# Will this change to a Trainium2 kernel pass its check?

The kernel runs 3 model parts in a row (eva02, sana, gemma270) on the 8 cores of one Trainium2 chip. It is written with Tile and Bass and kept as a source tree under src/, which a build step joins into one file. The check builds it, runs it in the instruction-level simulator with the race detector on, and compares the outputs with a reference. The source before the change passes.

## The change

~~~diff
--- a/src/common/env.py
+++ b/src/common/env.py
@@ -17,7 +17,7 @@
         self.rows = RowBias(tc, arena, "rows", "rows", 0, 2496, [
             ("e_b_down", 0, 0, e("b_down")), ("s_b_mdown", 0, 1344, s("b_mdown")), ("e_b_up", 32, 0, e("b_up")), ("s_b_v", 32, 1344, s("b_v")),
             ("e_b_o", 64, 0, e("b_o")), ("s_b_o", 64, 1344, s("b_o")), ("e_b_gate", 96, 0, e("b_gate")), ("s_b_k", 96, 1344, s("b_k"))])
-        self.expanded = None
+        self.expanded = self.h2 = self.normed = None
         self.sems, self.norms = {}, {n: scratch(arena, n, 4160 + 256 * i) for i, n in enumerate(NORMS)}
     def sem(self, name):
         if name not in self.sems:
--- a/src/eva02/attention.py
+++ b/src/eva02/attention.py
@@ -12,28 +12,30 @@
     pr.finish((K, 1))
     pr.turn((Q, 0))
     env.stream.pump(s, 14, after=(s.pe, pr.last))
-    pr.matmuls((V, 0), range(6))
+    pr.matmuls((V, 0), range(2))
     pr.turn((K, 1))
-    pr.finish((V, 0), range(6, 8))
-    pr.matmuls((Q, 1), range(4))
-    for u in ((K, 0), (K, 1), (Q, 0)):
+    pr.matmuls((V, 0), range(2, 5))
+    for u in ((K, 0), (Q, 0)):
         s.pe.wait(*pr.turned[u])
     mx.unit(0, 0, 0, [pr.read[K, 1]])
-    mx.unit(0, 1, 1, [pr.read[V, 0], pr.read[Q, 0]])
+    pr.finish((V, 0), range(5, 8))
+    mx.unit(1, 0, 1, [pr.read[V, 0], pr.read[Q, 0]])
+    pr.matmuls((Q, 1), range(4))
+    mx.unit(2, 0, 0)
     pr.finish((Q, 1), range(4, 8))
-    mx.unit(1, 0, 0)
-    pr.matmuls((V, 1), range(4))
+    mx.unit(3, 0, 1)
+    pr.matmuls((V, 1), range(3))
     pr.turn((Q, 1), on_pool=True)
-    mx.unit(1, 1, 1)
-    pr.finish((V, 1), range(4, 8))
+    s.pe.wait(*pr.turned[K, 1])
+    mx.unit(0, 1, 0)
+    pr.finish((V, 1), range(3, 8))
     env.stream.give(s, pr.load, pr.last)
     cache.load_values(env, s, t, s.pe, pr.last)
-    mx.unit(2, 0, 0)
+    mx.unit(1, 1, 1)
     pr.values(0, 6, pr.free[6])
-    mx.unit(2, 1, 1)
+    mx.unit(2, 1, 0)
     pr.values(1, 4, [pr.read[V, 1], pr.read[Q, 1]])
     s.pe.wait(*pr.free[7][0])
-    mx.unit(3, 0, 0)
     warm(7, 3)
     mx.unit(3, 1, 1)
     warm(7, 8)
@@ -57,7 +59,7 @@
     warm(7, 2)
     mix.divide(0, 2, end, on_act=False)
     end = mix.chunk(1, 3, rows, between=lambda r: warm(7, 3) if r == 1 else None)
-    warm(0, 8)
+    warm(0, 12)
     for i in range(2):
         s.hold_all([mix.s_read[i][0], (s.pe, s.pe.n)], env.arena.pairs[i])
     mix.divide(1, 3, end, on_act=True)
--- a/src/eva02/gate.py
+++ b/src/eva02/gate.py
@@ -1,11 +1,14 @@
 from src.common.ops import FN, MULT
 ORDER = (((0, 0), 2), ((0, 1), 3), ((1, 0), 0), ((1, 1), 1), ((0, 2), 2), ((1, 2), 3))
-def run(env, s, t):
+def products(env, s, t, loads, first, last):
     nc, ar, c = env.nc, env.arena, env.consts
-    a = s.act.sig(nc.scalar.copy(t["x2"][:], ar.pairs[0][:, :]))
-    s.hold(s.act, a, t["x2"])
-    loads, silu, hid, read, last = {}, {}, {}, {0: [(s.act, a)]}, {}
-    for n, ((tile, j), pair) in enumerate(ORDER):
+    silu, hid, read = {}, {}, {}
+    if first == 0:
+        s.act.wait(*env.normed)
+        a = s.act.sig(nc.scalar.copy(t["x2"][:], ar.pairs[0][:, :]))
+        s.hold(s.act, a, t["x2"], ar.pairs[0])
+    for n in range(first, last):
+        (tile, j), pair = ORDER[n]
         src, banks, done = t[("h2T", "h2T_par")[tile]], (2 * pair, 2 * pair + 1), []
         if j not in loads:
             loads[j] = [env.stream.take(s) for _ in range(2)]
@@ -15,13 +18,15 @@
             env.rows.open(c.ones, ar.bank(banks[i])[:, 0:448], ("e_b_gate", "e_b_up")[i], slice(j * 448, j * 448 + 448))
         for i in range(2):
             for k in range(8):
+                if first == 0:
+                    s.pe.wait(*env.h2[k])
                 v = nc.tensor.matmul(ar.bank(banks[i])[:, 0:448], src[:, k, :], loads[j][i][1][:, k, :], start=False, stop=k == 7)
             done.append(s.pe.sig(v))
             if tile:
                 env.stream.give(s, loads[j][i][0], done[i])
         out = t["hid"][:, tile, j * 448:j * 448 + 448]
         s.act.wait(s.pe, done[0])
-        if n > 2:
+        if n - 3 in hid:
             s.act.wait(s.dve, hid[n - 3])
         silu[n] = s.act.sig(nc.scalar.activation(out=t["silu"][:, n % 3], in_=ar.bank(banks[0])[:, 0:448], func=FN.Silu))
         s.dve.wait(s.pe, done[1])
@@ -29,11 +34,12 @@
         hid[n] = s.dve.sig(nc.vector.tensor_tensor(out=out, in0=ar.bank(banks[1])[:, 0:448], in1=t["silu"][:, n % 3], op=MULT))
         s.dve.wait(s.dve, hid[n])
         stat = s.dve.sig(nc.vector.bn_stats(out=t["stat"][:, tile, 6 * j:6 * j + 6], in_=out))
-        read[pair] = last[pair] = [(s.act, silu[n]), (s.dve, hid[n])]
-    for pair, readers in last.items():
-        for r in readers:
-            s.hold(*r, ar.pairs[pair])
-    s.hold(s.dve, stat, t["stat"], t["hid"])
-    nc.scalar.preload_act_table_set("abs_reciprocal_sqrt_and_small")
-    s.uses(t["h2T"], t["h2T_par"], t["silu"], c.half, env.rows.tile)
+        read[pair] = [(s.act, silu[n]), (s.dve, hid[n])]
+    for pair, readers in read.items():
+        s.hold_all(readers, ar.pairs[pair])
+    s.hold(s.dve, stat, t["stat"], t["hid"], t["silu"])
+def rest(env, s, t, loads):
+    products(env, s, t, loads, 2, 6)
+    env.nc.scalar.preload_act_table_set("abs_reciprocal_sqrt_and_small")
+    s.uses(t["h2T"], t["h2T_par"], env.consts.half, env.rows.tile)
 
--- a/src/eva02/hidden.py
+++ b/src/eva02/hidden.py
@@ -31,7 +31,7 @@
 def down_partner(env, s, t):
     nc, ar = env.nc, env.arena
     m, ready = scalars(env, s, t)
-    spin(nc, s, ar, 6, env.consts.ident, t["h2T"][:].rearrange("p a b -> p (a b)")[:, 0:512], 14, [])
+    spin(nc, s, ar, 6, env.consts.ident, t["h2T"][:].rearrange("p a b -> p (a b)")[:, 0:512], 7, [])
     par = turned(env, s, t, 1, m[1], ready[1], [4, 5], [], (s.act, s.dve))
     par.pair(0)
     par.pair(1)
--- a/src/eva02/layer.py
+++ b/src/eva02/layer.py
@@ -11,11 +11,11 @@
     ex.swap("mix", t["own"][:], t["mix"][:])
     env.stream.settle()
     with section("e_out") as s:
-        mlp_in.run(env, s, t)
+        loads = mlp_in.run(env, s, t)
     ex.to_partner("h_mlp", t["h2T_par"][:], t["h2T"][:])
     env.stream.settle()
     with section("e_gate") as s:
-        gate.run(env, s, t)
+        gate.rest(env, s, t, loads)
     ex.to_partner("stats", t["stat_par"][:], t["stat"][:])
     env.stream.settle()
     with section("e_down") as s:
--- a/src/eva02/mlp_in.py
+++ b/src/eva02/mlp_in.py
@@ -1,6 +1,7 @@
 from src.common.norm import RowNorm
 from src.common.turn import Turner
 from src.common.warm import spin
+from src.eva02.gate import products
 def open_residual(env, s, t):
     nc, ar, c = env.nc, env.arena, env.consts
     env.rows.wait(s)
@@ -36,10 +37,13 @@
     got = Turner(nc, s, ar, env.consts.ident, tiles, [2, 3, 6, 7], lanes=(s.act, s.dve)).all()
     for i, x in enumerate(got[1::2]):
         s.hold(*x, t["h2T"], ar.pairs[(1, 1, 3, 3)[i]])
-    s.hold(*q[3], pair)
+    env.h2, env.normed = got, q[3]
     nc.scalar.preload_act_table_set("silu_and_others")
 def run(env, s, t):
     open_residual(env, s, t)
     second_norm(env, s, t, out_projection(env, s, t))
+    loads = {}
+    products(env, s, t, loads, 0, 2)
     s.uses(t["own"], t["x_own"], t["xh_m"], env.consts.half, env.vec_a.cols, env.rows.tile)
+    return loads
 
--- a/src/eva02/own_norm.py
+++ b/src/eva02/own_norm.py
@@ -1,6 +1,6 @@
 import concourse.bass as bass
 from src.common.norm import RowNorm
-from src.common.ops import ADD
+from src.common.ops import ADD, MULT
 from src.common.warm import spin
 def loads(env, s, t, g):
     nc, c = env.nc, env.consts
@@ -56,11 +56,9 @@
     turn(1)
     statistics(3)
     env.vec_n.transpose(s, c.ident, ready, 7)
-    gains(env, s, t, 0, 2)
     turn(2)
-    gains(env, s, t, 2, 4)
     turn(3)
-    gains(env, s, t, 4, 8)
+    gains(env, s, t)
     done = biases(env, s, t)
     table(env, s, t, 0)
     table(env, s, t, 1)
@@ -80,12 +78,12 @@
     s.dve.wait(s.pe, p)
     s.uses(t["bias16"], env.stream.slot(0))
     return s.dve.sig(nc.vector.tensor_tensor(out=t["bias"][:], in0=ar.bank(6)[:, 0:3], in1=v.cols[:, 16:19], op=ADD))
-def gains(env, s, t, k0, k1):
+def gains(env, s, t):
     nc, v, w = env.nc, env.vec_n, env.stream.peek(0)
-    s.act.wait_dma(*env.stream.landed(0))
-    s.act.wait(s.dve, v.ready)
-    for k in range(k0, k1):
-        s.act.sig(nc.scalar.mul(t["w_gain"][:, :, k, :], w[:, :, k, :], v.cols[:, k:k + 1]))
+    s.dve.wait_dma(*env.stream.landed(0))
+    s.dve.wait(s.dve, v.ready)
+    for k in range(8):
+        s.dve.sig(nc.vector.tensor_scalar(out=t["w_gain"][:, :, k, :], in0=w[:, :, k, :], scalar1=v.cols[:, k:k + 1], scalar2=None, op0=MULT))
 def expand(env, s, t):
     nc = env.nc
     s.pool.wait_dma(env.sem("angles"), 64)
--- a/src/sana/layer.py
+++ b/src/sana/layer.py
@@ -11,9 +11,16 @@
     mx = attend.mix(env, s, t, q, bd)
     norm = mlp.out_projection(env, s, t, mx)
     free = cache.turn_keys(env, s, t, 3, [0, 1, 2])
-    mlp.second_norm(env, s, t, norm, free)
+    h2 = mlp.second_norm(env, s, t, norm, free)
+    mlp.keep_residual(env, s, t)
+    env.nc.scalar.preload_act_table_set("gelu_apprx_tanh_and_others")
+    up = []
+    own = mlp.up(env, s, t, 0, t["h2T_s"], up, (0, 1, 2), [], False, h2)
+    s.hold(*own[7], env.arena.pairs[0])
+    s.hold(*own[11], env.arena.pairs[1], t["hidT_s"])
     s.uses(*(t[n] for n in ("xh_s", "hT_s", "every", "qT", "bd", "mix_s", "mixT", "rden", "y")))
     s.uses(env.consts.half, env.vec_b.cols, env.rows.tile)
+    return up
 def enter_section(env, t, ex, loads):
     with env.lanes.section("s_enter") as s:
         enter.run(env, s, t, hidden.down_own(env, s, t, loads))
@@ -21,27 +28,25 @@
     env.stream.settle()
 def attention_section(env, t, ex):
     with env.lanes.section("s_attention") as s:
-        attention(env, s, t)
+        up = attention(env, s, t)
     ex.to_partner("h2_s", t["h2T_s_par"][:], t["h2T_s"][:])
     env.stream.settle()
-def mlp_sections(env, t, ex):
+    return up
+def mlp_sections(env, t, ex, up):
     section, nc = env.lanes.section, env.nc
     with section("s_up") as s:
-        nc.scalar.preload_act_table_set("gelu_apprx_tanh_and_others")
-        up, down, x3 = [], [], mlp.keep_residual(env, s, t)
-        own = mlp.up(env, s, t, 0, t["h2T_s"], up, (0, 1, 2), [], False)
-        par = mlp.up(env, s, t, 1, t["h2T_s_par"], up, (3, 4, 5), [x3[2]], True)
-        done = mlp.down(env, s, t, 1, down, (6, 7, 0), par, False, [own[3]])
+        down = []
+        par = mlp.up(env, s, t, 1, t["h2T_s_par"], up, (4, 5, 6), [], True)
+        done = mlp.down(env, s, t, 1, down, (7, 0, 1), par, False, [])
         for n in range(3):
             cols, lane = slice(n * 384, n * 384 + 384), (s.dve, s.act, s.dve)[n]
             lane.wait(s.pe, done[n])
-            src = env.arena.bank((6, 7, 0)[n])[:, 0:384]
+            src = env.arena.bank((7, 0, 1)[n])[:, 0:384]
             v = lane.sig(nc.scalar.copy(t["part_s"][:, cols], src) if lane is s.act else nc.vector.tensor_copy(t["part_s"][:, cols], src))
             s.hold(lane, v, t["part_s"], env.arena.pairs[3], env.arena.pairs[0])
         nc.scalar.preload_act_table_set("abs_reciprocal_sqrt_and_small")
-        s.hold(*own[11], env.arena.pairs[1], env.arena.pairs[0])
-        s.hold(*par[11], env.arena.pairs[1], env.arena.pairs[2], t["hidT_s"])
-        s.uses(t["h2T_s"], t["h2T_s_par"], env.vec_b.cols)
+        s.hold(*par[11], env.arena.pairs[2], env.arena.pairs[3], t["hidT_s"])
+        s.uses(t["h2T_s_par"], env.vec_b.cols)
     ex.to_partner("part_s", t["part_s_in"][:], t["part_s"][:])
     env.stream.settle()
     with section("s_down") as s:
--- a/src/sana/mlp.py
+++ b/src/sana/mlp.py
@@ -22,20 +22,23 @@
     q = [norm.apply(xh[:, n * 384:n * 384 + 384], ar.bank(5 + n)[:, 0:384]) for n in range(3)]
     tiles = [(xh[:, k * 128:k * 128 + 128], q[k // 3], v("s_g_m", k), v("s_b_m", k), t["h2T_s"][:, k, :]) for k in range(9)]
     got = Turner(nc, s, ar, env.consts.ident, tiles, [3, 4, 0, 1, 2], free, lanes=(s.act, s.dve)).all()
-    s.hold(*q[2], ar.pairs[2], ar.pairs[3])
     for i, bank in enumerate((3, 4, 0, 1, 2)):
         s.hold(*got[min(2 * i + 1, 8)], ar.pairs[bank // 2], t["h2T_s"])
+    s.act.wait(*q[2])
+    return got
 def keep_residual(env, s, t):
     out = []
     for n in range(3):
         out.append((s.act, s.act.sig(env.nc.scalar.copy(t["x3"][:, n * 384:n * 384 + 384], env.arena.bank(5 + n)[:, 0:384]))))
-    s.hold(*out[2], t["x3"])
+    s.hold(*out[2], t["x3"], env.arena.pairs[2], env.arena.pairs[3])
     return out
-def up(env, s, t, tile, src, loads, banks, free, give):
+def up(env, s, t, tile, src, loads, banks, free, give, ready=()):
     nc, ar, v, got, width = env.nc, env.arena, env.vec_b, [], lambda m: 128 if m < 11 else 32
     for w in free:
         s.pe.wait(*w)
     for k in range(9):
+        for x in ready[k:k + 1]:
+            s.pe.wait(*x)
         if k % 2 == 0 and len(loads) < 5:
             loads.append(env.stream.take(s))
         w = loads[k // 2][1][:, k % 2]
--- a/src/schedule.py
+++ b/src/schedule.py
@@ -33,9 +33,9 @@
         ex = exchange.Exchange(env.tc, cc)
         sana_layer.enter_section(env, t, ex, eva02_layer.run(env, t, ex))
         y0.send(ex)
-        sana_layer.attention_section(env, t, ex)
+        up = sana_layer.attention_section(env, t, ex)
         y0.store(ex)
-        sana_layer.mlp_sections(env, t, ex)
+        sana_layer.mlp_sections(env, t, ex, up)
         y1.send(ex)
         y1.store(ex)
         gemma_layer.attention_section(env, t, ex)
~~~

## Review

The change moves the first gate products into section e_out, moves the first sana up projection into s_attention, and moves w_gain to the vector engine. Which files make up src/, and where do the arena, the sections and the stream lie?

~~~text
$ wc -l src/*
    1 src/NAME
  206 src/build.py
   26 src/common/arena.py
   30 src/common/consts.py
   25 src/common/env.py
   39 src/common/exchange.py
   48 src/common/lanes.py
   28 src/common/norm.py
    6 src/common/ops.py
   13 src/common/outputs.py
   16 src/common/rowbias.py
   73 src/common/stream.py
   31 src/common/turn.py
   34 src/common/vectors.py
    7 src/common/warm.py
   65 src/eva02/attention.py
   38 src/eva02/gate.py
   84 src/eva02/hidden.py
   26 src/eva02/layer.py
   13 src/eva02/loads.py
   77 src/eva02/mixing.py
   44 src/eva02/mlp_in.py
  102 src/eva02/own_norm.py
   39 src/eva02/plan.py
   59 src/eva02/project.py
   41 src/eva02/scores.py
   62 src/gemma270/attend.py
   27 src/gemma270/cache.py
   29 src/gemma270/hand.py
   28 src/gemma270/layer.py
   28 src/gemma270/leave.py
   12 src/gemma270/loads.py
   68 src/gemma270/mlp.py
   26 src/gemma270/plan.py
   49 src/gemma270/project.py
   16 src/gemma270/rms.py
   17 src/main.py
   76 src/sana/attend.py
   79 src/sana/enter.py
   62 src/sana/layer.py
   12 src/sana/loads.py
   73 src/sana/mlp.py
   21 src/sana/plan.py
   42 src/schedule.py
 1898 total
~~~

The listing shows the arena, lanes and stream under src/common. How does lanes.py define sig, wait, hold, hold_all and uses, and what happens at a section's end?

~~~text
$ cat -n src/common/lanes.py | sed -n '1,48p'
1	from contextlib import contextmanager
2	class Lane:
3	    def __init__(self, eng, sem):
4	        self.eng, self.sem, self.n, self.seen = eng, sem, 0, {}
5	    def sig(self, inst):
6	        inst.then_inc(self.sem, 1)
7	        self.n += 1
8	        return self.n
9	    def wait(self, other, n):
10	        if n > self.seen.get(id(other), 0):
11	            self.seen[id(other)] = n
12	            self.eng.wait_ge(other.sem, n)
13	    def wait_dma(self, sem, n):
14	        self.eng.wait_ge(sem, n)
15	class Section:
16	    def __init__(self, nc, sems):
17	        self.pe, self.act, self.dve, self.pool = (
18	            Lane(e, s) for e, s in zip((nc.tensor, nc.scalar, nc.vector, nc.gpsimd), sems)
19	        )
20	        self.done, self.all, self.late, self.norm_read = {}, [], [], {}
21	    def hold(self, lane, n, *tensors):
22	        self.done.setdefault((lane.sem, n), []).extend(t[:] for t in tensors)
23	    def hold_all(self, waits, *tensors):
24	        for w in waits:
25	            self.hold(*w, *tensors)
26	    def uses(self, *tensors):
27	        self.all.extend(tensors)
28	    def close(self):
29	        for tensor, given in self.late:
30	            if not given():
31	                self.hold(self.pe, self.pe.n, tensor)
32	        lanes = [x for x in (self.pe, self.act, self.dve, self.pool) if x.n]
33	        for x in lanes:
34	            self.hold(x, x.n, *self.all)
35	        return self.done
36	class Lanes:
37	    def __init__(self, tc):
38	        self.tc = tc
39	        self.sets = [[tc.alloc_semaphore(f"{e}{i}") for e in ("pe", "act", "dve", "pool")] for i in range(2)]
40	        self.turn = 0
41	    @contextmanager
42	    def section(self, name):
43	        s = Section(self.tc.nc, self.sets[self.turn])
44	        self.turn ^= 1
45	        done = {}
46	        with self.tc.tile_critical(name=name, done=done):
47	            yield s
48	            done.update(s.close())
~~~

Lane.wait on lanes.py line 9 skips counts already seen, and close on lines 28-35 attaches the tensors of uses to the last count of each lane; the lanes start at zero each section. Hazard A: e_out writes silu, hid and stat early; which waits, holds and PSUM banks does mlp_in.py use ahead of them?

~~~text
$ cat -n src/eva02/mlp_in.py | sed -n '1,44p'
1	from src.common.norm import RowNorm
2	from src.common.turn import Turner
3	from src.common.warm import spin
4	def open_residual(env, s, t):
5	    nc, ar, c = env.nc, env.arena, env.consts
6	    env.rows.wait(s)
7	    s.pe.wait_dma(env.sem("x_own"), 16)
8	    env.vec_a.transpose(s, c.ident, 0, 7)
9	    env.vec_b.transpose(s, c.ident, 0, 6)
10	    for ch in range(2):
11	        c5 = slice(ch * 512, ch * 512 + 512)
12	        env.rows.open(c.ones, ar.bank(ch), "e_b_o", c5)
13	        nc.tensor.matmul(ar.bank(ch), c.ident, t["x_own"][:, c5], start=False, stop=False)
14	    spin(nc, s, ar, 2, c.ident, t["x_own"][:, 0:512], 6, [])
15	def out_projection(env, s, t):
16	    nc, ar = env.nc, env.arena
17	    norm = RowNorm(env, s, "e_m", 1e-6)
18	    loads = [env.stream.take(s) for _ in range(3)]
19	    for ch in range(2):
20	        c5 = slice(ch * 512, ch * 512 + 512)
21	        for k in range(8):
22	            v = nc.tensor.matmul(ar.bank(ch), t["own"][:, k, :], loads[k // 3][1][:, k % 3, c5], start=False, stop=k == 7)
23	        p = s.pe.sig(v)
24	        norm.chunk(ar.bank(ch), (s.pe, p))
25	    for n, _ in loads:
26	        env.stream.give(s, n, p)
27	    norm.finish()
28	    spin(nc, s, ar, 2, env.consts.ident, t["own"][:].rearrange("p a b -> p (a b)")[:, 0:512], 8, [])
29	    return norm
30	def second_norm(env, s, t, norm):
31	    s.act.wait(s.dve, env.vec_a.ready)
32	    s.dve.wait(s.dve, env.vec_a.ready)
33	    nc, ar, xh, v, pair = env.nc, env.arena, t["xh_m"], env.vec_a, env.arena.pairs[0]
34	    q = [norm.apply(xh[:, i * 256:i * 256 + 256], pair[:, i * 256:i * 256 + 256]) for i in range(4)]
35	    tiles = [(xh[:, k * 128:k * 128 + 128], q[k // 2], v("e_g_m", k), v("e_b_m", k), t["h2T"][:, k, :]) for k in range(8)]
36	    got = Turner(nc, s, ar, env.consts.ident, tiles, [2, 3, 6, 7], lanes=(s.act, s.dve)).all()
37	    for i, x in enumerate(got[1::2]):
38	        s.hold(*x, t["h2T"], ar.pairs[(1, 1, 3, 3)[i]])
39	    s.hold(*q[3], pair)
40	    nc.scalar.preload_act_table_set("silu_and_others")
41	def run(env, s, t):
42	    open_residual(env, s, t)
43	    second_norm(env, s, t, out_projection(env, s, t))
44	    s.uses(t["own"], t["x_own"], t["xh_m"], env.consts.half, env.vec_a.cols, env.rows.tile)
~~~

Hazard B: bank pairs 2 and 3 are reused in e_out by the gate products; what does the current gate.py do with pairs, order and waits?

~~~text
$ cat -n src/eva02/gate.py | sed -n '1,38p'
1	from src.common.ops import FN, MULT
2	ORDER = (((0, 0), 2), ((0, 1), 3), ((1, 0), 0), ((1, 1), 1), ((0, 2), 2), ((1, 2), 3))
3	def run(env, s, t):
4	    nc, ar, c = env.nc, env.arena, env.consts
5	    a = s.act.sig(nc.scalar.copy(t["x2"][:], ar.pairs[0][:, :]))
6	    s.hold(s.act, a, t["x2"])
7	    loads, silu, hid, read, last = {}, {}, {}, {0: [(s.act, a)]}, {}
8	    for n, ((tile, j), pair) in enumerate(ORDER):
9	        src, banks, done = t[("h2T", "h2T_par")[tile]], (2 * pair, 2 * pair + 1), []
10	        if j not in loads:
11	            loads[j] = [env.stream.take(s) for _ in range(2)]
12	        for w in read.get(pair, []):
13	            s.pe.wait(*w)
14	        for i in range(2):
15	            env.rows.open(c.ones, ar.bank(banks[i])[:, 0:448], ("e_b_gate", "e_b_up")[i], slice(j * 448, j * 448 + 448))
16	        for i in range(2):
17	            for k in range(8):
18	                v = nc.tensor.matmul(ar.bank(banks[i])[:, 0:448], src[:, k, :], loads[j][i][1][:, k, :], start=False, stop=k == 7)
19	            done.append(s.pe.sig(v))
20	            if tile:
21	                env.stream.give(s, loads[j][i][0], done[i])
22	        out = t["hid"][:, tile, j * 448:j * 448 + 448]
23	        s.act.wait(s.pe, done[0])
24	        if n > 2:
25	            s.act.wait(s.dve, hid[n - 3])
26	        silu[n] = s.act.sig(nc.scalar.activation(out=t["silu"][:, n % 3], in_=ar.bank(banks[0])[:, 0:448], func=FN.Silu))
27	        s.dve.wait(s.pe, done[1])
28	        s.dve.wait(s.act, silu[n])
29	        hid[n] = s.dve.sig(nc.vector.tensor_tensor(out=out, in0=ar.bank(banks[1])[:, 0:448], in1=t["silu"][:, n % 3], op=MULT))
30	        s.dve.wait(s.dve, hid[n])
31	        stat = s.dve.sig(nc.vector.bn_stats(out=t["stat"][:, tile, 6 * j:6 * j + 6], in_=out))
32	        read[pair] = last[pair] = [(s.act, silu[n]), (s.dve, hid[n])]
33	    for pair, readers in last.items():
34	        for r in readers:
35	            s.hold(*r, ar.pairs[pair])
36	    s.hold(s.dve, stat, t["stat"], t["hid"])
37	    nc.scalar.preload_act_table_set("abs_reciprocal_sqrt_and_small")
38	    s.uses(t["h2T"], t["h2T_par"], t["silu"], c.half, env.rows.tile)
~~~

The old gate section runs the copy of pair 0 into x2 first. Hazard B needs the order in which Turner frees its banks 2, 3, 6 and 7; what does turn.py return and which lanes signal each entry?

~~~text
$ cat -n src/common/turn.py | sed -n '1,31p'
1	from src.common.ops import ADD, FN, MULT
2	class Turner:
3	    def __init__(self, nc, s, arena, ident, tiles, banks, free=(), lanes=None):
4	        self.nc, self.s, self.arena, self.ident, self.tiles, self.banks = nc, s, arena, ident, tiles, banks
5	        self.got, self.readers, self.free, self.lanes = [], {}, free, lanes or (s.dve, s.act)
6	    def pair(self, i):
7	        nc, s, bank = self.nc, self.s, self.banks[i % len(self.banks)]
8	        for w in self.readers.get(bank, self.free):
9	            s.pe.wait(*w)
10	        part = self.tiles[2 * i:2 * i + 2]
11	        for j, (src, ready, *_) in enumerate(part):
12	            s.pe.wait(*ready)
13	            p = src.shape[-1]
14	            v = nc.tensor.transpose(self.arena.bank16(bank)[0:p, j * 128:j * 128 + 128], src, self.ident)
15	        n = s.pe.sig(v)
16	        lane = self.lanes[i % len(self.lanes)]
17	        lane.wait(s.pe, n)
18	        for j, (src, ready, g, b, dst) in enumerate(part):
19	            ps = self.arena.bank16(bank)[0:src.shape[-1], j * 128:j * 128 + 128]
20	            if lane is s.act:
21	                v = nc.scalar.activation(out=dst, in_=ps, func=FN.Identity, scale=g, bias=b) if g is not None else nc.scalar.copy(dst, ps)
22	            elif g is not None:
23	                v = nc.vector.tensor_scalar(out=dst, in0=ps, scalar1=g, scalar2=b, op0=MULT, op1=ADD)
24	            else:
25	                v = nc.vector.tensor_copy(dst, ps)
26	            self.got.append((lane, lane.sig(v)))
27	        self.readers[bank] = [self.got[-1]]
28	    def all(self):
29	        for i in range(-(-len(self.tiles) // 2)):
30	            self.pair(i)
31	        return self.got
~~~

Turner returns (lane, count) in tile order, act for banks 2 and 6, dve for 3 and 7, so waiting on h2[0..7] during product 0 precedes the opening of pair 3. Hazard C: x2 is copied from pair 0 after q[3]; which engines produce q in norm.py, and does act see every chunk?

~~~text
$ cat -n src/common/norm.py | sed -n '1,28p'
1	from src.common.ops import F32, FN, MULT, SUB
2	def scratch(arena, name, at):
3	    p = lambda n, w, o: arena.place(f"{name}_{n}", [128, w], F32, "consts", at + o)
4	    return {"st": p("st", 36, 0), "mv": p("mv", 2, 160), "rs": p("rs", 1, 192)}
5	class RowNorm:
6	    def __init__(self, env, s, site, eps):
7	        self.site = site
8	        self.nc, self.s, self.m, self.eps, self.n = env.tc.nc, s, env.norms[site], env.consts.eps[eps], 0
9	        s.uses(*self.m.values(), env.consts.small)
10	    def chunk(self, src, *ready):
11	        i, self.n = self.n, self.n + 1
12	        for w in ready:
13	            self.s.dve.wait(*w)
14	        if i == 0 and self.s.norm_read.get(self.site):
15	            self.s.dve.wait(*self.s.norm_read[self.site])
16	        self.last = self.s.dve.sig(self.nc.vector.bn_stats(out=self.m["st"][:, 6 * i:6 * i + 6], in_=src))
17	        return self.last
18	    def finish(self):
19	        nc, s, m = self.nc, self.s, self.m
20	        s.dve.wait(s.dve, self.last)
21	        a = s.dve.sig(nc.vector.bn_aggr(out=m["mv"][:], in_=m["st"][:, 0:6 * self.n]))
22	        s.act.wait(s.dve, a)
23	        self.ready = s.act.sig(nc.scalar.activation(out=m["rs"][:], in_=m["mv"][:, 1:2], func=FN.Abs_reciprocal_sqrt, bias=self.eps, scale=1.0))
24	    def apply(self, out, src):
25	        s, m = self.s, self.m
26	        s.dve.wait(s.act, self.ready)
27	        s.norm_read[self.site] = (s.act, self.ready)
28	        return s.dve, s.dve.sig(self.nc.vector.tensor_scalar(out=out, in0=src, scalar1=m["mv"][:, 0:1], scalar2=m["rs"][:, 0:1], op0=SUB, op1=MULT))
~~~

norm.py line 28 puts each apply on dve, so q[3] covers the earlier q on that lane; act's wait for it also follows the chunk reads. Hazard F: sana up(0) writes banks 0 to 2, which Turner also uses. When does mlp.up first write each bank?

~~~text
$ cat -n src/sana/mlp.py | sed -n '1,73p'
1	from src.common.norm import RowNorm
2	from src.common.ops import ADD, FN
3	from src.common.turn import Turner
4	from src.common.warm import spin
5	def out_projection(env, s, t, mx):
6	    nc, ar = env.nc, env.arena
7	    norm = RowNorm(env, s, "s_m", 1e-5)
8	    loads = [env.stream.take(s) for _ in range(3)]
9	    for n in range(3):
10	        for k in range(9):
11	            s.pe.wait(*mx[k])
12	            v = nc.tensor.matmul(ar.bank(5 + n)[:, 0:384], t["mixT"][:, k, :], loads[k // 3][1][:, k % 3, n * 384:n * 384 + 384], start=False, stop=k == 8)
13	        p = s.pe.sig(v)
14	        norm.chunk(ar.bank(5 + n)[:, 0:384], (s.pe, p))
15	    for n, _ in loads:
16	        env.stream.give(s, n, p)
17	    norm.finish()
18	    spin(nc, s, ar, 0, env.consts.ident, t["mixT"][:].rearrange("p a b -> p (a b)")[:, 0:512], 4, [])
19	    return norm
20	def second_norm(env, s, t, norm, free):
21	    nc, ar, xh, v = env.nc, env.arena, t["xh_s"], env.vec_b
22	    q = [norm.apply(xh[:, n * 384:n * 384 + 384], ar.bank(5 + n)[:, 0:384]) for n in range(3)]
23	    tiles = [(xh[:, k * 128:k * 128 + 128], q[k // 3], v("s_g_m", k), v("s_b_m", k), t["h2T_s"][:, k, :]) for k in range(9)]
24	    got = Turner(nc, s, ar, env.consts.ident, tiles, [3, 4, 0, 1, 2], free, lanes=(s.act, s.dve)).all()
25	    s.hold(*q[2], ar.pairs[2], ar.pairs[3])
26	    for i, bank in enumerate((3, 4, 0, 1, 2)):
27	        s.hold(*got[min(2 * i + 1, 8)], ar.pairs[bank // 2], t["h2T_s"])
28	def keep_residual(env, s, t):
29	    out = []
30	    for n in range(3):
31	        out.append((s.act, s.act.sig(env.nc.scalar.copy(t["x3"][:, n * 384:n * 384 + 384], env.arena.bank(5 + n)[:, 0:384]))))
32	    s.hold(*out[2], t["x3"])
33	    return out
34	def up(env, s, t, tile, src, loads, banks, free, give):
35	    nc, ar, v, got, width = env.nc, env.arena, env.vec_b, [], lambda m: 128 if m < 11 else 32
36	    for w in free:
37	        s.pe.wait(*w)
38	    for k in range(9):
39	        if k % 2 == 0 and len(loads) < 5:
40	            loads.append(env.stream.take(s))
41	        w = loads[k // 2][1][:, k % 2]
42	        for m in list(range(8)) + ([11, 8, 9, 10] if k == 8 else [8, 9, 10, 11]):
43	            p = width(m)
44	            ps = ar.bank(banks[m // 4])[0:p, m % 4 * 128:m % 4 * 128 + 128]
45	            x = nc.tensor.matmul(ps, w[:, m * 128:m * 128 + p], src[:, k, :], start=k == 0 and m % 4 == 0, stop=k == 8 and m in (3, 7, 10))
46	        n = s.pe.sig(x)
47	        if give and (k % 2 or k == 8):
48	            env.stream.give(s, loads[k // 2][0], n)
49	    s.act.wait(s.pe, n)
50	    for m in range(12):
51	        p = width(m)
52	        ps = ar.bank(banks[m // 4])[0:p, m % 4 * 128:m % 4 * 128 + 128]
53	        a = s.act.sig(nc.scalar.activation(out=t["hidT_s"][0:p, tile, m, :], in_=ps, func=FN.Gelu_apprx_tanh, bias=v("s_b_mup", m)[0:p], scale=1.0))
54	        got.append((s.act, a))
55	    return got
56	def down(env, s, t, tile, loads, banks, hid, bias, free):
57	    nc, ar, done = env.nc, env.arena, {}
58	    for w in free:
59	        s.pe.wait(*w)
60	    for n in range(3):
61	        if bias:
62	            env.rows.open(env.consts.ones, ar.bank(banks[n])[:, 0:384], "s_b_mdown", slice(n * 384, n * 384 + 384))
63	    for k in range(12):
64	        if k % 3 == 0 and len(loads) < 4:
65	            loads.append(env.stream.take(s))
66	        if hid:
67	            s.pe.wait(*hid[k])
68	        p = 128 if k < 11 else 32
69	        for n in range(3):
70	            x = nc.tensor.matmul(ar.bank(banks[n])[:, 0:384], t["hidT_s"][0:p, tile, k, :], loads[k // 3][1][0:p, k % 3, n * 384:n * 384 + 384], start=not bias and k == 0, stop=k == 11)
71	            if k == 11:
72	                done[n] = s.pe.sig(x)
73	    return done
~~~

Turner's banks 3, 4, 0, 1, 2 serve pairs of tiles in that order, so bank 0 is read for got[4:6], bank 1 for got[6:8] and bank 2 for got[8]. Which waits in sana/layer.py stood between those reads and up before the change?

~~~text
$ cat -n src/sana/layer.py | sed -n '1,62p'
1	from src.common.ops import ADD
2	from src.eva02 import hidden
3	from src.gemma270 import cache, hand
4	from src.sana import attend, enter, mlp
5	def attention(env, s, t):
6	    q = attend.query(env, s, t)
7	    attend.open_residual(env, s, t)
8	    free = cache.turn_keys(env, s, t, 2, [3, 4], lanes=(s.act, s.dve))
9	    bd = attend.gather_states(env, s, t, free)
10	    env.stream.lift("states", s, s.pe, s.pe.n)
11	    mx = attend.mix(env, s, t, q, bd)
12	    norm = mlp.out_projection(env, s, t, mx)
13	    free = cache.turn_keys(env, s, t, 3, [0, 1, 2])
14	    mlp.second_norm(env, s, t, norm, free)
15	    s.uses(*(t[n] for n in ("xh_s", "hT_s", "every", "qT", "bd", "mix_s", "mixT", "rden", "y")))
16	    s.uses(env.consts.half, env.vec_b.cols, env.rows.tile)
17	def enter_section(env, t, ex, loads):
18	    with env.lanes.section("s_enter") as s:
19	        enter.run(env, s, t, hidden.down_own(env, s, t, loads))
20	    ex.gather("states", t["every"][:], t["state"][:], block=True)
21	    env.stream.settle()
22	def attention_section(env, t, ex):
23	    with env.lanes.section("s_attention") as s:
24	        attention(env, s, t)
25	    ex.to_partner("h2_s", t["h2T_s_par"][:], t["h2T_s"][:])
26	    env.stream.settle()
27	def mlp_sections(env, t, ex):
28	    section, nc = env.lanes.section, env.nc
29	    with section("s_up") as s:
30	        nc.scalar.preload_act_table_set("gelu_apprx_tanh_and_others")
31	        up, down, x3 = [], [], mlp.keep_residual(env, s, t)
32	        own = mlp.up(env, s, t, 0, t["h2T_s"], up, (0, 1, 2), [], False)
33	        par = mlp.up(env, s, t, 1, t["h2T_s_par"], up, (3, 4, 5), [x3[2]], True)
34	        done = mlp.down(env, s, t, 1, down, (6, 7, 0), par, False, [own[3]])
35	        for n in range(3):
36	            cols, lane = slice(n * 384, n * 384 + 384), (s.dve, s.act, s.dve)[n]
37	            lane.wait(s.pe, done[n])
38	            src = env.arena.bank((6, 7, 0)[n])[:, 0:384]
39	            v = lane.sig(nc.scalar.copy(t["part_s"][:, cols], src) if lane is s.act else nc.vector.tensor_copy(t["part_s"][:, cols], src))
40	            s.hold(lane, v, t["part_s"], env.arena.pairs[3], env.arena.pairs[0])
41	        nc.scalar.preload_act_table_set("abs_reciprocal_sqrt_and_small")
42	        s.hold(*own[11], env.arena.pairs[1], env.arena.pairs[0])
43	        s.hold(*par[11], env.arena.pairs[1], env.arena.pairs[2], t["hidT_s"])
44	        s.uses(t["h2T_s"], t["h2T_s_par"], env.vec_b.cols)
45	    ex.to_partner("part_s", t["part_s_in"][:], t["part_s"][:])
46	    env.stream.settle()
47	    with section("s_down") as s:
48	        done = mlp.down(env, s, t, 0, down, (2, 3, 4), None, True, [])
49	        for n, _ in down:
50	            env.stream.give(s, n, done[2])
51	        x = s.dve.sig(nc.vector.tensor_tensor(out=t["x3"][:], in0=t["x3"][:], in1=t["part_s_in"][:], op=ADD))
52	        y = []
53	        s.dve.wait(s.dve, x)
54	        for n in range(3):
55	            cols = slice(n * 384, n * 384 + 384)
56	            s.dve.wait(s.pe, done[n])
57	            y.append((s.dve, s.dve.sig(nc.vector.tensor_tensor(out=t["y1"][:, cols], in0=t["x3"][:, cols], in1=env.arena.bank(2 + n)[:, 0:384], op=ADD))))
58	        s.hold(*y[2], t["y1"])
59	        hand.turn_last_rows(env, s, t, y[0:2], 6, [])
60	        s.uses(t["x3"], t["part_s_in"], t["hidT_s"], env.rows.tile, env.consts.half, *env.arena.pairs[1:4])
61	    ex.swap("tokens", t["x_in"][:], t["hand"][:].rearrange("p s k b -> p s (k b)"), block=True)
62	    env.stream.settle()
~~~

mlp.py line 45 writes banks 0, 1 and 2 all in pass k=0, where, of Turner's reads, the new code has awaited ready[0] alone, while bank 0 is still read by got[4:6] on act: hazard F is open so far. It also depends on the free list that Turner hands to PE for banks 3, 4, 0, 1 and 2. What does cache.turn_keys return, and could any entry of it be later than the reads of banks 0 to 2?

~~~text
$ cat -n src/gemma270/cache.py | sed -n '1,27p'
1	from src.gemma270.loads import KEY_TILES
2	def load_values(env, s, t, lane, n):
3	    nc = env.nc
4	    nc.sync.wait_ge(lane.sem, n)
5	    for b in range(2):
6	        nc.sync.dma_start(out=t["V"][:, b], in_=env.ins["gemma270_v_past"][b, 0].rearrange("(p t) e -> p t e", p=128)).then_inc(env.sem("values"), 16)
7	    s.uses(t["V"])
8	def turn_keys(env, s, t, i, banks, free=(), lanes=None):
9	    nc, ar = env.nc, env.arena
10	    b, t0, t1 = KEY_TILES[i]
11	    load, w = env.stream.take(s)
12	    lanes, read, n = lanes or (s.act,), {}, 0
13	    for j in range(2):
14	        for a in range(t0, t1, 4):
15	            z, bank, lane = min(a + 4, t1), banks[n % len(banks)], lanes[n % len(lanes)]
16	            for x in read.get(bank, free):
17	                s.pe.wait(*x)
18	            for k in range(a, z):
19	                v = nc.tensor.transpose(ar.bank16(bank)[:, (k - a) * 128:(k - a) * 128 + 128], w[:, k - t0, j * 128:j * 128 + 128], env.consts.ident)
20	            p = s.pe.sig(v)
21	            lane.wait(s.pe, p)
22	            dst, src = t["KT"][:, b, j, a * 128:z * 128], ar.bank16(bank)[:, 0:(z - a) * 128]
23	            read[bank] = [(lane, lane.sig(nc.scalar.copy(dst, src) if lane is s.act else nc.vector.tensor_copy(dst, src)))]
24	            n += 1
25	    env.stream.give(s, load, p)
26	    s.uses(t["KT"])
27	    return [x for r in read.values() for x in r]
~~~

turn_keys returns act reads of an earlier pass over banks 0 to 2, which are older than Turner's reads, so it does not guard them. Where in docs/ is the race detector's ordering rule for PSUM accesses of two engines described?

~~~text
$ grep -rnE '[Rr]ace.?detect|happens.before|vector.clock' docs
(library or docs, not printed)
~~~

The grep pointed to docs/trainium-docs/memories/02-psum.md lines 189 and 206. What exactly does the detector count as a PSUM conflict?

~~~text
$ cat -n docs/trainium-docs/memories/02-psum.md | sed -n '184,212p'
(library or docs, not printed)
~~~

The page 02-psum.md says that unordered accesses of two engines to one bank and quadrant raise a conflict. Does the check report such a conflict in s_attention on banks 0 to 2?

## Verdict

1. The change moves x2 and gate products 0 and 1 into e_out, the residual copy and up(0) into s_attention, w_gain to dve, and reorders the score units.
2. e_out: all h2 entries are waited in product 0, before pair 3 opens; act waits q[3] on dve (norm.py 28) before reading pair 0. silu and stat are held at the last stat. No loss was found.
3. Heaviest risk: up(0) on banks 0 to 2. Turner uses banks 3, 4, 0, 1, 2 (mlp.py 24): act reads bank 0 for got[4:6], dve bank 1 for got[6:8], act bank 2 for got[8].
4. Before, the section boundary with its pair holds (mlp.py 26-27) ordered these reads before up.
5. Now, of Turner's reads, pass k adds a wait for ready[k] alone, and pass k=0 writes all three banks (mlp.py 42-45) with got[0] alone of them awaited. The free list is empty; turn_keys' reads are older.
6. PE overwrites bank 0 unordered with act's read: a data race.

Forecast: data race.

## The check

~~~text
tile_stack_eva02_sana_gemma270.py: 42 modules, 1753 lines
E   concourse.bass_interp.WorkerRaceCondition: Worker process crashed during simulation: 1 (exit code 1), 2 (exit code 1), 3 (exit code 1), 4 (exit code 1), 5 (exit code 1), 6 (exit code 1), 7 (exit code 1), 8 (exit code 1)
E   Worker 1 raised bass_rust.PsumBankConflict: PSUM bank conflict (core 0): Activation READ(pair0) and the earlier PE WRITE(pair0) both use PSUM bank 0, partitions 0-31, and nothing orders them: the earlier instruction is PE instruction #1062 and engine Activation is only synchronized with PE instructions through #1055. Two engines may not access one 2048-byte PSUM bank within the same 32-partition quadrant at the same time, reads included and whether or not their bytes overlap (here partitions 0-127 on PE and 0-127 on Activation): the bank is one single-ported RAM per partition and the hardware does not arbitrate. On trn2 the NEFF runs to completion and NRT reports TRAINIUM_NC_ERROR_TYPE_PSUM_COLLISION (NRT_EXEC_COMPLETED_WITH_ERR, code 1004), a colliding read can return corrupted data and a colliding Activation or DVE write is mostly dropped; measured for every pairing of a PE write, an Activation read or write and a DVE read or write in one block, clean across quadrants and across banks. Order the two with a semaphore wait, or put them on different banks. (neuron-cc's scheduler f
E   Prior Instruction I-6348 :  PE Matmult out=[dt.float32@pair0_set+384:[[1024, 128], [1, 128]]] in=[dt.bfloat16@timed_kernel/h2T_s_194_set:[[1152, 128], [1, 128]], dt.bfloat16@timed_kernel/slot2_96_set+384:[[3584, 128], [1, 128]]] start_tensor_calc=False stop_tensor_calc=False tile_size=(128, 128) tile_position=(0, 0)  layer=timed_kernel
E   Current Instruction I-6327 : ACT Activation wait:S[pe0]>=76 out=[dt.bfloat16@timed_kernel/h2T_s_194_set+512:[[1152, 128], [1, 128]]] in=[dt.bfloat16@pair0_set:[[2048, 128], [1, 128]], dt.float32@timed_kernel/vec_b_cols_116_set+31:[[128, 128], [1, 1]], dt.float32@timed_kernel/vec_b_cols_116_set+22:[[128, 128], [1, 1]], 0] func=ActivationFunctionType.Identity  update:S[act0]++1 layer=timed_kernel
E   Prior WRITE AP: PhysicalAccessPattern(ap=[[1024, 128], [1, 128]], offset=384, dtype=dt.float32, dynamic_ap_info=None, memref='pair0', memsetref='pair0_set', shape_register=None, bass_ap=None)
E   Current READ AP: PhysicalAccessPattern(ap=[[2048, 128], [1, 128]], offset=0, dtype=dt.bfloat16, dynamic_ap_info=None, memref='pair0', memsetref='pair0_set', shape_register=None, bass_ap=None)
E   Prior Instruction Traceback:
E     File "test_sim_stack_eva02_sana_gemma270.py", line 1161, in test_tile_stack_eva02_sana_gemma270
E       _rtest()
E     File "test_sim_stack_eva02_sana_gemma270.py", line 867, in test_tile_stack_eva02_sana_gemma270
E       _ret = tile_stack_eva02_sana_gemma270_kernel(tc, ins, outs)
E     File "src/main.py:17, in tile_stack_eva02_sana_gemma270_kernel
E       schedule__run(common_env__Env(tc, common_arena__Arena(tc.nc, ctx), ins), outs)
E     File "src/schedule.py:36, in schedule__run
E       up = sana_layer__attention_section(env, t, ex)
E     File "src/sana/layer.py:31, in sana_layer__attention_section
E       up = sana_layer__attention(env, s, t)
E     File "src/sana/layer.py:18, in sana_layer__attention
E       own = sana_mlp__up(env, s, t, 0, t["h2T_s"], up, (0, 1, 2), [], False, h2)
E     File "src/sana/mlp.py:48, in sana_mlp__up
E       x = nc.tensor.matmul(ps, w[:, m * 128:m * 128 + p], src[:, k, :], start=k == 0 and m % 4 == 0, stop=k == 8 and m in (3, 7, 10))
E   Current Instruction Traceback:
E     File "test_sim_stack_eva02_sana_gemma270.py", line 1161, in test_tile_stack_eva02_sana_gemma270
E       _rtest()
E     File "test_sim_stack_eva02_sana_gemma270.py", line 867, in test_tile_stack_eva02_sana_gemma270
E       _ret = tile_stack_eva02_sana_gemma270_kernel(tc, ins, outs)
E     File "src/main.py:17, in tile_stack_eva02_sana_gemma270_kernel
E       schedule__run(common_env__Env(tc, common_arena__Arena(tc.nc, ctx), ins), outs)
E     File "src/schedule.py:36, in schedule__run
E       up = sana_layer__attention_section(env, t, ex)
E     File "src/sana/layer.py:31, in sana_layer__attention_section
E       up = sana_layer__attention(env, s, t)
E     File "src/sana/layer.py:14, in sana_layer__attention
E       h2 = sana_mlp__second_norm(env, s, t, norm, free)
E     File "src/sana/mlp.py:24, in sana_mlp__second_norm
E       got = common_turn__Turner(nc, s, ar, env.consts.ident, tiles, [3, 4, 0, 1, 2], free, lanes=(s.act, s.dve)).all()
E     File "src/common/turn.py:30, in all
E       self.pair(i)
E     File "src/common/turn.py:21, in pair
E       v = nc.scalar.activation(out=dst, in_=ps, func=common_ops__FN.Identity, scale=g, bias=b) if g is not None else nc.scalar.copy(dst, ps)
E   (The other workers' errors are in this exception's `raised`, and on stderr.)
1 failed
~~~

## Finding the cause

The answer is yes: the run reports PsumBankConflict on bank 0 of pair0 between the up matmul of PE, called at layer.py line 18, and the Turner read of act, called at mlp.py line 24. Does the check pass once Turner keeps to banks 3 and 4 and leaves 0 to 2 to up?

The message names the PE matmul of up at mlp.py line 48, pair0 offset 384, input h2T_s, as the earlier write, and act's read of pair0 in Turner (turn.py line 21) into h2T_s+512, which is tile 4, as unordered with it. Act waits for PE count 76, the transposes, and nothing orders the later matmul behind the read. Turner at mlp.py line 24 uses banks 3, 4, 0, 1, 2, each once, so PE waits there for no reader of its own. The call at layer.py line 18 passes an empty free list, and pass k=0 waits, of Turner's reads, for h2[0] alone but writes banks 0, 1 and 2. Moving up into s_attention set this off, since the section boundary had guarded those banks through the holds of second_norm.

~~~diff
--- a/src/sana/mlp.py
+++ b/src/sana/mlp.py
@@ -21,8 +21,8 @@
     nc, ar, xh, v = env.nc, env.arena, t["xh_s"], env.vec_b
     q = [norm.apply(xh[:, n * 384:n * 384 + 384], ar.bank(5 + n)[:, 0:384]) for n in range(3)]
     tiles = [(xh[:, k * 128:k * 128 + 128], q[k // 3], v("s_g_m", k), v("s_b_m", k), t["h2T_s"][:, k, :]) for k in range(9)]
-    got = Turner(nc, s, ar, env.consts.ident, tiles, [3, 4, 0, 1, 2], free, lanes=(s.act, s.dve)).all()
-    for i, bank in enumerate((3, 4, 0, 1, 2)):
+    got = Turner(nc, s, ar, env.consts.ident, tiles, [3, 4], free, lanes=(s.act, s.dve)).all()
+    for i, bank in enumerate((3, 4, 3, 4, 3)):
         s.hold(*got[min(2 * i + 1, 8)], ar.pairs[bank // 2], t["h2T_s"])
     s.act.wait(*q[2])
     return got
~~~

The check likely passes. Turner waits for its own readers on banks 3 and 4 and for turn_keys' reads before its first transpose, so up finds banks 0 to 2 free and can still start pass by pass on h2. No other conflict was found, though the exchange code was not read.

~~~text
tile_stack_eva02_sana_gemma270.py: 42 modules, 1753 lines
Relative error of output 0 in the simulator: 4.780e-03
Relative error of output 1 in the simulator: 4.270e-03
Relative error of output 2 in the simulator: 5.753e-03
1 passed
~~~

## Why

The change put up(0) into s_attention, after the transposes of second_norm's Turner. In src/sana/mlp.py that Turner used banks 3, 4, 0, 1, 2 once each, and up was called with an empty free list. Of this Turner's reads, pass k=0 awaited h2[0] alone, yet wrote banks 0, 1 and 2; nothing ordered act's read of bank 0 for tile 4 of h2T_s against PE's matmul. The run reported PsumBankConflict for that pair. With the Turner on banks 3 and 4 and the hold loop matched, the check passed; the runs do not show banks 1 and 2 conflicting, nor separate the two edits.

Here up(0) on banks 0 to 2 held in the section after that Turner's held reads, or with the Turner on other banks, and failed when both shared those banks in one section with only h2[0] of its reads awaited first.

Read before the verdict: src/common/lanes.py:1-48, src/eva02/mlp_in.py:1-44, src/eva02/gate.py:1-38, src/common/turn.py:1-31, src/common/norm.py:1-28, src/sana/mlp.py:1-73, src/sana/layer.py:1-62, src/gemma270/cache.py:1-27, docs/trainium-docs/memories/02-psum.md:184-212.
